# Will this change to a Trainium2 kernel pass its check?

The kernel runs 4 model parts in a row (aimv2, gmlpb, mamba370, rnnt) on the 8 cores of one Trainium2 chip. It is written with Tile and Bass and kept as a source tree under src/, which a build step joins into one file. The check builds it, runs it in the instruction-level simulator with the race detector on, and compares the outputs with a reference. The source before the change passes.

## The change

~~~diff
--- a/src/gmlpb/dense_out.py
+++ b/src/gmlpb/dense_out.py
@@ -47,7 +47,7 @@
         drive.bias_columns(k)
         Feed(rest_sums(k, k.bank[0], 0, 2)).drain()
         summed = pe.n
-        last = warm(k, k.bank[4], 1, 64)
+        last = warm(k, k.bank[4], 4)
         k.pool(nc.gpsimd.memset(k["pre"][:, :, 0:4], 0.0))
         rest_out(k, k.bank[0], summed, "x1_1")
         finished(k, ["bank0", "bank1", "bank3", "bank5", "bank6", "bank7"], (pe, summed), (dve, dve.n), (k.act, copied))
--- a/src/mamba370/partial.py
+++ b/src/mamba370/partial.py
@@ -1,6 +1,6 @@
 from src.common.dims import ALU
 from src.common.vectors import column
-BANKS = ((3, "F0"), (1, "Uz1"), (2, "Uz0"), (7, "vd"))
+BANKS = ((5, "X2"), (1, "Uz1"), (2, "Uz0"), (7, "vd"))
 class Partial:
     def __init__(self, k, s):
         self.k, self.s = k, s
--- a/src/mamba370/sequence.py
+++ b/src/mamba370/sequence.py
@@ -1,10 +1,13 @@
+from src.aimv2.down import rest_out, rest_sums
 from src.common.dims import LN_EXP
 from src.common.lanes import Steps
+from src.common.pe import Feed
 from src.common.section import behind, finished, section
 from src.mamba370 import link, steps
 from src.mamba370.mix import Mix
 from src.mamba370.partial import Partial
 from src.mamba370.project import Project, in_order
+from src.rnnt import drive, loop
 from src.rnnt.loads import biases
 EXP = "exp_and_others"
 def sequence(k):
@@ -85,16 +88,30 @@
         p.silu("z0")
         mix.finish(0)
         nc.scalar.preload_act_table_set(LN_EXP)
-        mix.join(3)
+        s.need(nc.tensor, "behind")
+        rest = Feed(rest_sums(k, bank[0], 2, 4))
+        rest.drain()
+        summed = k.pe.n
         for t in range(4):
             part.product(t, 0)
+        mix.join(3)
         mix.product(3)
+        s.need(nc.tensor, "F0", "X3")
+        drive.biases(k, "rz")
+        loop.early(k, loop.R, loop.Z)
         mix.finish(1)
+        s.need(nc.tensor, "F1")
+        drive.biases(k, "n")
+        loop.early(k, loop.N)
+        opened = k.pe.n
         for t in range(4):
             part.product(t, 1)
             part.out(t, *(act if t % 2 else dve))
-        for b, name in ((1, "O1"), (4, "F1"), (5, "X2"), (6, "X3")):
-            finished(k, f"bank{b}", s.at[name])
+        rest_out(k, bank[0], summed, "x1_1")
+        finished(k, ["bank3", "bank4", "bank6"], (k.pe, opened))
+        finished(k, "bank0", (k.dve, k.dve.n))
+        for t, b in enumerate((5, 1, 2, 7)):
+            finished(k, f"bank{b}", s.at[f"O{t}"])
         finished(k, ["dtap", "dskip"], s.at["K1"])
         finished(k, "gfull", s.at["wo"])
         finished(k, "pre", s.at["C0"])
--- a/src/rnnt/drive.py
+++ b/src/rnnt/drive.py
@@ -1,12 +1,13 @@
 from src.common.dims import A
 from src.common.pe import mm
 from src.common.vectors import column
-GATES = (("r", 0, 4), ("n", 2, 5), ("z", 1, 6))
+GATES = (("r", 0, 3), ("n", 2, 4), ("z", 1, 6))
 def sums(k, bank):
     return k.bank[bank][:, 0:4 * A].rearrange("p (t a) -> p t a", t=4)
-def biases(k):
-    for _, gate, bank in GATES:
-        mm(k, sums(k, bank), k["ident"][:], k["rbias"][:, 4 * gate:4 * gate + 4].unsqueeze(2).to_broadcast([128, 4, A]), True)
+def biases(k, names):
+    for name, gate, bank in GATES:
+        if name in names:
+            mm(k, sums(k, bank), k["ident"][:], k["rbias"][:, 4 * gate:4 * gate + 4].unsqueeze(2).to_broadcast([128, 4, A]), True)
 def bias_columns(k):
     return k.dve(k.nc.vector.tensor_copy(k["rbias"][:], column(k, "rnnt_b_in", 12)))
 def drive(k, ready):
--- a/src/rnnt/last.py
+++ b/src/rnnt/last.py
@@ -9,17 +9,14 @@
 def last(k):
     nc = k.nc
     with section(k, "last"):
-        drive.biases(k)
-        first_n = loop.early(k)
-        rest = Feed(rest_sums(k, k.bank[0], 2, 22))
-        rest.take()
+        rest = Feed(rest_sums(k, k.bank[0], 4, 22))
         padded = k.pool(nc.gpsimd.memset(k["trC"][:], 0.0))
         gained = own.gained(k)
         product = Feed(own.w_out(k, gained, k.bank[2]))
-        product.take(2)
-        own.squares(k, gained, 0, k.bank[3])
         product.take()
-        scale = own.scale(k, own.squares(k, gained, 1, k.bank[3]), k.bank[3])
+        own.squares(k, gained, 0, k.bank[1])
+        product.take()
+        scale = own.scale(k, own.squares(k, gained, 1, k.bank[1]), k.bank[1])
         product.drain()
         nc.scalar.preload_act_table_set(SIGMOID)
         ready = own.add(k, scale, k.bank[2], k.pe.n, "y2T0")
@@ -33,7 +30,7 @@
             if i in (0, 7):
                 at["rows"] = own.rows(k, at.get("second", ready), k.bank[2], f"y2T{i // 7}")
             if i in (4, 5):
-                at["sums"] = own.add_up(k, i - 4, k.bank[3])
+                at["sums"] = own.add_up(k, i - 4, k.bank[1])
             rest.take(REST[i])
             if i == 9:
                 at["rest"] = k.pe.n
@@ -46,10 +43,10 @@
             if i in (0, 7):
                 own.rows_out(k, at["rows"], k.bank[2], i // 7)
             if i == 5:
-                at["second"] = own.add(k, scale, k.bank[3], at["sums"], "y2T1")
+                at["second"] = own.add(k, scale, k.bank[1], at["sums"], "y2T1")
             if i == 9:
                 rest_out(k, k.bank[0], at["rest"], "y0_1")
-        end = loop.loop(k, driven, first_n, between, after)
+        end = loop.loop(k, driven, between, after)
         nc.scalar.preload_act_table_set(LN_EXP)
         end = mlp.mlp(k, end)
         finished(k, "y3", (k.dve, end))
--- a/src/rnnt/loop.py
+++ b/src/rnnt/loop.py
@@ -1,11 +1,11 @@
-from src.common.dims import ACT, ALU, SEQ, STEPS
+from src.common.dims import A, ACT, ALU, SEQ, STEPS
 from src.common.pe import flip, mm
 from src.rnnt import drive
-R, N, Z, DRIVE_N = 4, 1, 6, 5
+R, N, Z = 3, 4, 6
 BACK = ((R, 0), (N, 2), (Z, 1))
 def _sums(k, bank, i):
     if bank == N:
-        return k.bank[N][:, 0:4 * SEQ].rearrange("p (t b) -> p t b", t=4)
+        return k.bank[N][:, 4 * A + 4 * SEQ * i:4 * A + 4 * SEQ * (i + 1)].rearrange("p (t b) -> p t b", t=4)
     return _slot(drive.sums(k, bank), i)
 def _slot(t, i):
     return t[:, :, SEQ * i:SEQ * i + SEQ]
@@ -13,7 +13,7 @@
     out = _sums(k, bank, i)
     for t in range(4):
         for kt in range(4):
-            last = mm(k, out[:, t], k[f"rback{kt // 2}"][:, kt % 2, gate, 128 * t:128 * t + 128], state[:, kt, :], bank == N and t == kt == 0, kt == 3)
+            last = mm(k, out[:, t], k[f"rback{kt // 2}"][:, kt % 2, gate, 128 * t:128 * t + 128], state[:, kt, :], False, kt == 3)
     return k.pe(last)
 def first(k, bank):
     nc, dve = k.nc, k.dve
@@ -21,13 +21,15 @@
     k.pe.hold(nc.vector, c)
     dve(nc.vector.tensor_copy(k["h0T"][:], view))
     return dve(nc.vector.tensor_copy(k["state0"][:], view))
-def early(k):
+def early(k, *banks):
     k.stream.ready(k.nc.tensor, "rback0", "rback1")
-    return {bank: _back(k, bank, gate, k["h0T"], 0) for bank, gate in BACK}[N]
-def loop(k, driven, first_n, between, after):
+    for bank, gate in BACK:
+        if bank in banks:
+            _back(k, bank, gate, k["h0T"], 0)
+def loop(k, driven, between, after):
     nc, pe, act, dve = k.nc, k.pe, k.act, k.dve
     rg, zg, ng, rn, rn2, gap, part = (k[n] for n in ("rg", "zg", "ng", "rn", "rn2", "gap", "part"))
-    done, moved = {R: driven["r"], N: max(first_n, driven["n"]), Z: driven["z"]}, 0
+    done, moved = {R: driven["r"], N: driven["n"], Z: driven["z"]}, 0
     for i in range(STEPS):
         old, new = k[f"state{i % 2}"], k[f"state{1 - i % 2}"]
         if i:
@@ -39,7 +41,7 @@
         pe.hold(nc.vector, done[N])
         dve(nc.vector.tensor_tensor(rn[:], rg[:], _sums(k, N, i), ALU.mult))
         dve.hold(nc.vector)
-        c = dve(nc.vector.tensor_tensor(rn2[:], rn[:], _sums(k, DRIVE_N, i), ALU.add))
+        c = dve(nc.vector.tensor_tensor(rn2[:], rn[:], _slot(drive.sums(k, N), i), ALU.add))
         dve.hold(nc.scalar, c)
         c = act(nc.scalar.activation(ng[:], rn2[:], ACT.Tanh))
         pe.hold(nc.scalar, done[Z])
~~~

## Review

The change moves RNN-T bank assignments, the early matmuls and several finished records. This read of src/mamba370/sequence.py is to show which events and banks the section uses at its start, and what stands before the moved lines.

~~~text
$ cat -n src/mamba370/sequence.py | sed -n '1,80p'
1	from src.common.dims import LN_EXP
2	from src.common.lanes import Steps
3	from src.common.section import behind, finished, section
4	from src.mamba370 import link, steps
5	from src.mamba370.mix import Mix
6	from src.mamba370.partial import Partial
7	from src.mamba370.project import Project, in_order
8	from src.rnnt.loads import biases
9	EXP = "exp_and_others"
10	def sequence(k):
11	    nc, bank = k.nc, k.bank
12	    act, dve = (nc.scalar, k.act), (nc.vector, k.dve)
13	    with section(k, "mamba_sequence"):
14	        s = Steps(k)
15	        p, mix, part = Project(k, s), Mix(k, s, bank[5:7]), Partial(k, s)
16	        in_order(k, s)
17	        s.need(nc.sync, "in4")
18	        k.stream.issue("rin1")
19	        rows = biases(k, k.io[0])
20	        p.dense("3", bank[1])
21	        steps.sizes(k, s, bank[7])
22	        part.gain()
23	        p.evac("3", *dve)
24	        p.dense("2", bank[2])
25	        steps.logs(k, s, bank[7])
26	        nc.scalar.preload_act_table_set(EXP)
27	        p.dense("0", bank[0])
28	        p.evac("2", *dve)
29	        steps.softplus(k, s)
30	        steps.run(k, s, bank[7])
31	        p.dense("1", bank[1], "E3")
32	        p.evac("0", *act)
33	        steps.parts(k, s, bank[7])
34	        steps.rows(k, s, bank[7])
35	        p.evac("1", *act)
36	        p.conv("2", bank[3])
37	        steps.rows_out(k, s, bank[7])
38	        p.conv("3", bank[4])
39	        p.tanh("2")
40	        mix.spread(0)
41	        p.silu("2")
42	        mix.spread(1)
43	        p.tanh("3")
44	        mix.cut(0)
45	        p.conv("1", bank[3], "U2")
46	        p.silu("3")
47	        mix.near(0)
48	        mix.cut(1)
49	        p.conv("0", bank[4], "U3")
50	        p.tanh("1")
51	        mix.near(1)
52	        link.links(k, s, [bank[2], bank[0], bank[7]])
53	        p.silu("1")
54	        p.tanh("0")
55	        p.dense("z1", bank[1], "E1")
56	        link.diagonal(k, s)
57	        mix.far(0)
58	        p.silu("0")
59	        link.behind(k, s)
60	        mix.acc = bank[3:5]
61	        mix.spread(2)
62	        mix.skip(0, "U1")
63	        link.turn_values(k, s, bank[7], "behind")
64	        mix.far(1)
65	        mix.cut(2)
66	        mix.join(0)
67	        mix.spread(3)
68	        mix.skip(1, "U0")
69	        p.dense("z0", bank[2], "behind")
70	        k.stream.release("wf", k.pe, k.pe.n)
71	        p.tanh("z1")
72	        link.values(k, s, bank[7])
73	        mix.near(2)
74	        mix.product(0)
75	        mix.cut(3)
76	        mix.join(1)
77	        mix.far(2)
78	        mix.product(1)
79	        p.silu("z1")
80	        p.tanh("z0")
~~~

Lines 1 to 80 show the section up to tanh z0, with bank0 given to dense 0 and to link.links. This read is to show the remaining lines of the section and its finished records.

~~~text
$ cat -n src/mamba370/sequence.py | sed -n '80,130p'
80	        p.tanh("z0")
81	        mix.near(3)
82	        mix.join(2)
83	        mix.far(3)
84	        mix.product(2)
85	        p.silu("z0")
86	        mix.finish(0)
87	        nc.scalar.preload_act_table_set(LN_EXP)
88	        mix.join(3)
89	        for t in range(4):
90	            part.product(t, 0)
91	        mix.product(3)
92	        mix.finish(1)
93	        for t in range(4):
94	            part.product(t, 1)
95	            part.out(t, *(act if t % 2 else dve))
96	        for b, name in ((1, "O1"), (4, "F1"), (5, "X2"), (6, "X3")):
97	            finished(k, f"bank{b}", s.at[name])
98	        finished(k, ["dtap", "dskip"], s.at["K1"])
99	        finished(k, "gfull", s.at["wo"])
100	        finished(k, "pre", s.at["C0"])
101	        finished(k, "u", s.at["K1"])
102	        finished(k, [f"th{n}" for n in range(4)], s.at["Uz0"])
103	        finished(k, "bmd", (k.io[0], rows))
104	        for f in range(2):
105	            finished(k, f"send5_{f}", s.at[f"F{f}"])
106	            finished(k, f"sendb_{f}", s.at[f"O{2 * f}"], s.at[f"O{2 * f + 1}"])
107	        k.stream.release("mwos", *s.at["Y3"])
108	        behind(k)
~~~

This read of src/mamba370/partial.py is to show which events product and out wait for and what they write.

~~~text
$ cat -n src/mamba370/partial.py | sed -n '1,60p'
1	from src.common.dims import ALU
2	from src.common.vectors import column
3	BANKS = ((3, "F0"), (1, "Uz1"), (2, "Uz0"), (7, "vd"))
4	class Partial:
5	    def __init__(self, k, s):
6	        self.k, self.s = k, s
7	    def gain(self):
8	        k, g = self.k, self.k.nc.gpsimd
9	        self.s.need(g, "dt")
10	        for f in range(2):
11	            cols = column(k, "mamba370_g_o", 16).rearrange("p (c f) -> p f c", f=2)[:, f]
12	            g.tensor_copy(k["gfull"][:, f], cols.unsqueeze(2).to_broadcast([128, 8, 64]))
13	        k.stream.ready(g, "mwos")
14	        for f in range(2):
15	            last = g.tensor_scalar(k["mwos"][:, f], k["mwos"][:, f], column(k, "own_g_o", 2)[:, f:f + 1], None, ALU.mult)
16	        self.s.mark("wo", k.pool, last)
17	    def product(self, t, f):
18	        k, s, nc = self.k, self.s, self.k.nc
19	        number, reader = BANKS[t]
20	        s.need(nc.tensor, "wo", reader)
21	        s.need(nc.tensor, f"F{f}")
22	        last = nc.tensor.matmul(k.bank[number][:], k["mwos"][:, f, 128 * t:128 * t + 128], k[f"send5_{f}"][:].rearrange("p c l -> p (c l)"), start=f == 0, stop=f == 1)
23	        s.mark(f"Y{t}", k.pe, last)
24	    def out(self, t, engine, lane):
25	        k, s = self.k, self.s
26	        s.need(engine, f"Y{t}")
27	        copy = engine.copy if engine is k.nc.scalar else engine.tensor_copy
28	        s.mark(f"O{t}", lane, copy(k[f"sendb_{t // 2}"][:, :, t % 2, :], k.bank[BANKS[t][0]][:].rearrange("p (c l) -> p c l", c=8)))
~~~

This read of src/mamba370/mix.py is to show who writes and reads banks 3 to 6 and where F0, F1, X2 and X3 are recorded.

~~~text
$ cat -n src/mamba370/mix.py | sed -n '1,80p'
1	from src.common.dims import ACT, ALU
2	from src.mamba370.config import BEHIND, BLOCKS, HEAD
3	from src.mamba370.project import cores, time
4	class Mix:
5	    def __init__(self, k, s, banks):
6	        self.k, self.s, self.banks, self.acc = k, s, banks, None
7	    def spread(self, h):
8	        k, s = self.k, self.s
9	        s.need(k.nc.tensor, "rows", *([f"X{h - 2}"] if h > 1 else []))
10	        s.mark(f"S{h}", k.pe, k.nc.tensor.matmul(self.banks[h % 2][:], k["heads"][:, h:h + 1].to_broadcast([12, 128]), k["run3"][:], start=True, stop=True))
11	    def cut(self, h):
12	        k, s = self.k, self.s
13	        s.need(k.nc.vector, f"S{h}", "columns", *([f"D{h - 2}"] if h > 1 else []))
14	        bank = self.banks[h % 2][:].rearrange("p (a t) -> p a t", a=4)
15	        s.mark(f"M{h}", k.dve, k.nc.vector.tensor_tensor(k[f"dg{h % 2}"][:], bank, k["runt"][:, :, h].unsqueeze(2).to_broadcast([128, 4, 128]), ALU.min))
16	    def near(self, h):
17	        k, s, rc = self.k, self.s, self.k["runc"]
18	        s.need(k.nc.scalar, f"M{h}", "columns", *([f"J{h - 2}"] if h > 1 else []))
19	        for a in range(4):
20	            last = k.nc.scalar.activation(k[f"fd{h % 2}"][:, 128 * a:128 * a + 128], k[f"dg{h % 2}"][:, a, :], ACT.Exp, bias=rc[:, a, h:h + 1])
21	        s.mark(f"D{h}", k.act, last)
22	    def far(self, h):
23	        k, s, rc = self.k, self.s, self.k["runc"]
24	        s.need(k.nc.scalar, f"M{h}")
25	        for a, (lo, cols) in enumerate(BEHIND):
26	            last = k.nc.scalar.activation(k[f"fd{h % 2}"][:, BLOCKS + lo:BLOCKS + lo + cols], self.banks[h % 2][:, 128 * a + 128:512], ACT.Exp, bias=rc[:, a, h:h + 1])
27	        s.mark(f"X{h}", k.act, last)
28	    def join(self, h):
29	        k, s = self.k, self.s
30	        s.need(k.nc.vector, f"X{h}", "diagonal", "behind", *([f"R{h - 2}"] if h > 1 else []))
31	        s.mark(f"J{h}", k.dve, k.nc.vector.tensor_tensor(k[f"lt{h % 2}"][:], k[f"fd{h % 2}"][:], k["gt"][:], ALU.mult))
32	    def skip(self, f, *after):
33	        k, s = self.k, self.s
34	        s.need(k.nc.tensor, f"U{f}", *after)
35	        s.mark(f"K{f}", k.pe, k.nc.tensor.matmul(self.acc[f][:], k["dskip"][:, f, :], k["u"][:, f, :], start=True, stop=False, skip_group_check=True))
36	    def product(self, h):
37	        k, s, nc, i = self.k, self.s, self.k.nc, h % 2
38	        out = self.acc[h // 2][HEAD * i:HEAD * i + HEAD, :]
39	        s.need(nc.tensor, f"J{h}", "vd")
40	        for a in range(4):
41	            last = nc.tensor.matmul(out[:, 128 * a:128 * a + 128], k["vd"][:, a, h, :], k[f"lt{i}"][:, 128 * a:128 * a + 128], start=False, stop=a == 3, skip_group_check=True)
42	            if a < 3:
43	                lo, cols = BEHIND[a]
44	                last = nc.tensor.matmul(out[:, 128 * a + 128:512], k["vd"][:, a, h, :], k[f"lt{i}"][:, BLOCKS + lo:BLOCKS + lo + cols], start=False, stop=False, skip_group_check=True)
45	        s.mark(f"R{h}", k.pe, last)
46	    def finish(self, f):
47	        k, s = self.k, self.s
48	        send = k[f"send5_{f}"][:].rearrange("p c l -> p (c l)")
49	        s.need(k.nc.vector, f"R{2 * f}", f"R{2 * f + 1}", f"Uz{f}")
50	        for out, mix, gate in zip(cores(send), time(self.acc[f][:]), cores(k["zs"][:, f, :])):
51	            last = k.nc.vector.tensor_tensor(out, mix, gate, ALU.mult)
52	        s.mark(f"F{f}", k.dve, last)
~~~

F0 closes bank3, F1 closes bank4, and X2 and X3 close banks 5 and 6 for their Mix readers. The readiness of rback0 and rback1 is open, as are bank0's content and zero-region starts. Where in src/ are stream pieces issued, and where is the Stream class?

~~~text
$ grep -rnE 'stream\.(issue|release|ready)|class Stream|rin[01]|GATES' src
src/aimv2/down.py:10:        k.stream.ready(nc.tensor, f"down{n}{f // 8}")
src/aimv2/down.py:28:            k.stream.ready(nc.tensor, f"down{n}{f // 8}")
src/aimv2/down.py:37:            k.stream.release(f"down{n}{j}", k.pe, k.pe.n)
src/aimv2/project.py:12:            k.stream.ready(nc.tensor, f"wo{h // 4}")
src/aimv2/project.py:28:                k.stream.release(f"wo{j}", k.pe, c)
src/aimv2/dense.py:16:        k.stream.issue("wout0")
src/aimv2/dense.py:23:        k.stream.issue("wpg")
src/aimv2/dense.py:40:                k.stream.issue(ISSUE[g])
src/aimv2/attention.py:43:        k.stream.issue("gate4")
src/aimv2/attention.py:96:        k.stream.issue("gu5")
src/aimv2/gate_up.py:20:            k.stream.ready(k.nc.tensor, name)
src/aimv2/gate_up.py:28:                k.stream.release(f"{m}{f // 4}", k.pe, k.pe.n)
src/aimv2/gate_up.py:30:                k.stream.release("gu5", k.pe, k.pe.n)
src/schedule.py:14:         *gmlpb_loads.W_IN, *aimv2_loads.DOWN[1][:2], gmlpb_loads.W_OUT[1], aimv2_loads.DOWN[1][2], mamba_loads.W_OUT[2], *mamba_loads.W_OUT[:2], *rnnt_loads.GATES[2:],
src/schedule.py:15:         *rnnt_loads.GATES[:2], *rnnt_loads.DENSE]
src/common/stream.py:4:class Stream:
src/gmlpb/dense_in.py:31:        k.stream.ready(nc.tensor, name)
src/gmlpb/dense_in.py:53:            k.stream.ready(nc.tensor, *[name for name, *_ in pieces])
src/gmlpb/dense_in.py:61:        k.stream.release(f"win{j}", pe, pe.n)
src/gmlpb/dense_out.py:14:        k.stream.ready(nc.tensor, "wout0", "wout1")
src/gmlpb/dense_out.py:26:                k.stream.issue("down12")
src/gmlpb/dense_out.py:33:            k.stream.release(f"wout{h}", pe, c)
src/gmlpb/offset.py:6:    k.stream.ready(nc.scalar, name)
src/gmlpb/offset.py:18:        k.stream.release(f"wp{h}", k.pool, c)
src/gmlpb/position.py:8:        k.stream.ready(g, name)
src/gmlpb/position.py:14:            k.stream.release(name, k.pool, c)
src/gmlpb/spatial.py:23:                        k.stream.issue("wout1")
src/mamba370/partial.py:13:        k.stream.ready(g, "mwos")
src/mamba370/sequence.py:18:        k.stream.issue("rin1")
src/mamba370/sequence.py:70:        k.stream.release("wf", k.pe, k.pe.n)
src/mamba370/sequence.py:107:        k.stream.release("mwos", *s.at["Y3"])
src/mamba370/own.py:37:    k.stream.ready(k.nc.tensor, "mwo0", "mwo1")
src/mamba370/own.py:48:                        k.stream.release(f"mwo{h}", k.pe, k.pe.n)
src/mamba370/weights.py:11:    k.stream.ready(nc.vector, name)
src/mamba370/weights.py:19:    k.stream.release(name, dve, dve(last), last=part > 0)
src/rnnt/drive.py:4:GATES = (("r", 0, 4), ("n", 2, 5), ("z", 1, 6))
src/rnnt/drive.py:8:    for _, gate, bank in GATES:
src/rnnt/drive.py:14:    k.stream.ready(nc.tensor, "rin0", "rin1")
src/rnnt/drive.py:17:    for name, gate, bank in GATES:
src/rnnt/drive.py:24:        k.stream.release(f"rin{h}", pe, pe.n)
(48 lines in all)
~~~

The drive stage now adds into banks 3, 4 and 6. Which holds and start flags does src/rnnt/drive.py give them?

~~~text
$ cat -n src/rnnt/drive.py | sed -n '1,40p'
1	from src.common.dims import A
2	from src.common.pe import mm
3	from src.common.vectors import column
4	GATES = (("r", 0, 4), ("n", 2, 5), ("z", 1, 6))
5	def sums(k, bank):
6	    return k.bank[bank][:, 0:4 * A].rearrange("p (t a) -> p t a", t=4)
7	def biases(k):
8	    for _, gate, bank in GATES:
9	        mm(k, sums(k, bank), k["ident"][:], k["rbias"][:, 4 * gate:4 * gate + 4].unsqueeze(2).to_broadcast([128, 4, A]), True)
10	def bias_columns(k):
11	    return k.dve(k.nc.vector.tensor_copy(k["rbias"][:], column(k, "rnnt_b_in", 12)))
12	def drive(k, ready):
13	    nc, pe, xT = k.nc, k.pe, k["y2T0"]
14	    k.stream.ready(nc.tensor, "rin0", "rin1")
15	    k.dve.hold(nc.tensor, ready)
16	    done = {}
17	    for name, gate, bank in GATES:
18	        out = sums(k, bank)
19	        for t in range(4):
20	            for kt in range(4):
21	                last = mm(k, out[:, t], k[f"rin{kt // 2}"][:, kt % 2, gate, 128 * t:128 * t + 128], xT[:, kt, 0:A], False, kt == 3)
22	        done[name] = pe(last)
23	    for h in range(2):
24	        k.stream.release(f"rin{h}", pe, pe.n)
25	    return done
~~~

The loop now occupies banks 3, 4 and 6 up to the last step, and bank1 serves own. Which banks does src/rnnt/mlp.py use, above all its early part?

~~~text
$ cat -n src/rnnt/mlp.py | sed -n '1,70p'
1	from src.common.dims import ACT, ALU, SEQ, STEPS
2	from src.common.pe import mm, warm
3	from src.common.norms import rstd
4	from src.common.vectors import column
5	from src.rnnt.config import DIM, EARLY
6	def _input(k):
7	    return k.bank[7][:, 0:256].rearrange("p (j t) -> p j t", j=4)
8	def _trail(k, lo, hi, last):
9	    for j in range(4):
10	        for kt in range(4):
11	            out = mm(k, _input(k)[:, j, lo:hi], k["rwo"][:, kt, 128 * j:128 * j + 128], k["trC"][:, kt, lo:hi], False, last and kt == 3)
12	    return k.pe(out)
13	def early(k, ready):
14	    k.dve.hold(k.nc.tensor, ready)
15	    k.stream.ready(k.nc.tensor, "rwo")
16	    mm(k, _input(k), k["ident"][:], k["y2T0"][:], True)
17	    _trail(k, 0, EARLY, False)
18	def norm(k, c):
19	    nc, pe, act, dve = k.nc, k.pe, k.act, k.dve
20	    x, wide = _input(k), lambda t: t.unsqueeze(1).to_broadcast([128, 4, 64])
21	    bo = column(k, "rnnt_b_o", 4).unsqueeze(2).to_broadcast([128, 4, 64])
22	    warm(k, k.bank[2], 1)
23	    pe.hold(nc.vector, c)
24	    c = dve(nc.vector.tensor_tensor(k["rxb"][:], x, bo, ALU.add))
25	    dve(nc.vector.tensor_tensor(k["x3"][:], x, bo, ALU.add))
26	    dve.hold(nc.tensor, c)
27	    for j in range(4):
28	        last = nc.tensor.matmul(k.bank[1][:, 0:64], k["ones"][:], k["rxb"][:, j, :], start=j == 0, stop=j == 3)
29	    c = pe(last)
30	    warm(k, k.bank[2], 3)
31	    pe.hold(nc.vector, c)
32	    dve.hold(nc.vector)
33	    c = dve(nc.vector.scalar_tensor_tensor(k["xc"][:], wide(k.bank[1][:, 0:64]), -1 / DIM, k["x3"][:], ALU.mult, ALU.add))
34	    dve.hold(nc.scalar, c)
35	    squared = act(nc.scalar.activation(k["xsq"][:], k["xc"][:], ACT.Square))
36	    low = dve(nc.vector.tensor_tensor(k["xlo"][:], k["x3"][:], k["rxb"][:], ALU.subtract))
37	    dve.hold(nc.vector, c)
38	    for j in range(4):
39	        gained = dve(nc.vector.tensor_scalar(k["xg"][:, j], k["xc"][:, j], column(k, "rnnt_g_m", 4)[:, j:j + 1], None, ALU.mult))
40	    act.hold(nc.tensor, squared)
41	    for j in range(4):
42	        last = nc.tensor.matmul(k.bank[0][:, 0:64], k["ones"][:], k["xsq"][:, j, :], start=j == 0, stop=j == 3)
43	    c = pe(last)
44	    act.hold(nc.vector, rstd(k, k["xrs"][:], k.bank[0][:, 0:64], [(pe, c)], 1 / DIM))
45	    for j in range(2):
46	        _rows(k, j, slice(0, 256), k["ones"][64:65, 0:64], k["bmd"][64:65, 256 * j:256 * j + 256], True)
47	    dve.hold(nc.tensor, low)
48	    for part in ("rxb", "xlo"):
49	        for j in range(4):
50	            _rows(k, j // 2, slice(128 * (j % 2), 128 * (j % 2) + 128), k[part][:, j, :], k["ident"][:], False)
51	    warm(k, k.bank[2], 2)
52	    dve.hold(nc.vector, gained)
53	    g, b = k["xg"], column(k, "rnnt_b_m", 4)
54	    dve(nc.vector.tensor_tensor(g[:], g[:], wide(k["xrs"][:]), ALU.mult))
55	    dve.hold(nc.vector)
56	    for j in range(4):
57	        c = dve(nc.vector.tensor_scalar(k["rhT"][:, j], g[:, j], b[:, j:j + 1], None, ALU.add))
58	    return c
59	def up(k, ready):
60	    nc, pe, act, dve, bias = k.nc, k.pe, k.act, k.dve, column(k, "rnnt_b_mup", 16)
61	    k.stream.ready(nc.tensor, "rup0", "rup1", "rdn0", "rdn1")
62	    done = []
63	    for g in range(4):
64	        bank = k.bank[2 + g]
65	        for i in range(4):
66	            f = 4 * g + i
67	            for kt in range(4):
68	                dve.hold(nc.tensor, ready - 3 + kt)
69	                last = nc.tensor.matmul(bank[:, 64 * i:64 * i + 64], k[f"rup{f // 8}"][:, kt, 128 * (f % 8):128 * (f % 8) + 128], k["rhT"][:, kt], start=kt == 0, stop=kt == 3)
70	        c = pe(last)
~~~

The slots of rback0 and rback1 are open. How does src/common/stream.py issue loads, wait for slots and count arrivals?

~~~text
$ cat -n src/common/stream.py | sed -n '1,80p'
1	from src.common.arena import RING, SLOT, SLOTS
2	from src.common.lanes import Lane
3	from src.common.section import finished
4	class Stream:
5	    def __init__(self, k, loads, slots):
6	        self.k, self.loads, self.next = k, loads, 0
7	        self.lane = [Lane(k.tc, f"slot{s}") for s in range(SLOTS + 1)]
8	        self.slot = {load[0]: s for load, s in zip(loads, slots, strict=True)}
9	        self.holder, self.freed = {}, set()
10	        self.credit, self.arrival = {}, {}
11	        k.lanes += self.lane
12	        k.loose |= set(self.lane)
13	    def restart(self):
14	        self.credit, self.arrival = {}, {}
15	    def take(self, engine):
16	        name, shape, _ = self.loads[self.next]
17	        s = self.slot[name]
18	        old = self.holder.get(s)
19	        assert old is None or old in self.freed, f"{name} would overwrite {old}, which is still in use"
20	        for lane, count in self.credit.pop(s, ()):
21	            lane.hold(engine, count)
22	        self.holder[s] = name
23	        self.next += 1
24	        return self.k.place(name, RING + SLOT * s, shape)
25	    def issue(self, upto):
26	        k = self.k
27	        while upto not in self.holder.values() or self.holder[self.slot[upto]] != upto:
28	            name, _, parts = self.loads[self.next]
29	            t, lane = self.take(k.nc.sync), self.lane[self.slot[name]]
30	            for where, src in parts(k):
31	                lane.dma(k.nc.sync.dma_start(out=t[where], in_=src))
32	            self.arrival[name] = lane.n
33	            finished(k, name, (lane, lane.n))
34	    def ready(self, engine, *names):
35	        for name in names:
36	            if name in self.arrival:
37	                self.lane[self.slot[name]].hold(engine, self.arrival[name])
38	    def release(self, name, lane, count, last=True):
39	        s = self.slot[name]
40	        arrived = [(self.lane[s], self.arrival[name])] if name in self.arrival else []
41	        finished(self.k, name, *arrived, (lane, count))
42	        if last:
43	            self.credit[s] = ((lane, count),)
44	            self.freed.add(name)
~~~

The position of each piece in LOADS decides its slot. How does src/rnnt/loads.py name and count its pieces?

~~~text
$ grep -rnE . src/rnnt/loads.py
1:ALL = slice(None)
2:def _gates(name, h):
3:    return lambda k: [((ALL, ALL, g), k.ins[name][256 * h:256 * h + 256, 512 * g:512 * g + 512].rearrange("(k p) n -> p k n", p=128)) for g in range(3)]
4:def _plain(name, lo, n, k0, k1):
5:    return lambda k: [((ALL, ALL, slice(c, c + 256)), k.ins[name][k0:k1, lo + c:lo + c + 256].rearrange("(k p) n -> p k n", p=128)) for c in range(0, n, 256)]
6:GATES = [(f"rin{h}", [128, 2, 3, 512], _gates("rnnt_w_in", h)) for h in range(2)]
7:GATES += [(f"rback{h}", [128, 2, 3, 512], _gates("rnnt_w_back", h)) for h in range(2)]
8:DENSE = [("rwo", [128, 4, 512], _plain("rnnt_w_o", 0, 512, 0, 512))]
9:DENSE += [(f"rup{h}", [128, 4, 1024], _plain("rnnt_w_mup", 1024 * h, 1024, 0, 512)) for h in range(2)]
10:DENSE += [(f"rdn{h}", [128, 8, 512], _plain("rnnt_w_mdown", 0, 512, 1024 * h, 1024 * h + 1024)) for h in range(2)]
11:def biases(k, lane):
12:    return lane.dma(k.nc.sync.dma_start(out=k["bmd"][64:65, :], in_=k.ins["rnnt_b_mdown"].unsqueeze(0)))
~~~

The bank0 hazard depends on the last reader of bank0 before the new sums. What does src/mamba370/link.py order around the behind event?

~~~text
$ cat -n src/mamba370/link.py | sed -n '1,80p'
1	from src.common.dims import ALU, BF16
2	from src.mamba370.config import BEHIND, BLOCKS, T
3	def links(k, s, banks):
4	    nc = k.nc
5	    s.places = ((banks[0], 0), (banks[1], 0), (banks[2], 0), (banks[1], 384))
6	    s.need(nc.tensor, "U2", "U3")
7	    for a, (bank, at) in enumerate(s.places):
8	        t0 = 128 * a
9	        s.mark(f"L{a}", k.pe, nc.tensor.matmul(bank[:, at:at + T - t0], k["u"][:, 2, t0:t0 + 128], k["u"][:, 3, t0:T], start=True, stop=True))
10	def diagonal(k, s):
11	    s.need(k.nc.vector, "L3")
12	    for a, (bank, at) in enumerate(s.places):
13	        last = k.nc.vector.tensor_tensor(k["gt"][:, 128 * a:128 * a + 128], bank[:, at:at + 128], k["causal"][:], ALU.mult)
14	    s.mark("diagonal", k.dve, last)
15	def behind(k, s):
16	    s.need(k.nc.scalar, "diagonal")
17	    for a in range(3):
18	        bank, at = s.places[a]
19	        lo, n = BEHIND[a]
20	        last = k.nc.scalar.copy(k["gt"][:, BLOCKS + lo:BLOCKS + lo + n], bank[:, at + 128:at + 128 + n])
21	    s.mark("behind", k.act, last)
22	def turn_values(k, s, bank, *after):
23	    nc, ps = k.nc, bank[:].bitcast(BF16)
24	    s.need(nc.tensor, "U0", "U1", *after)
25	    for r in range(4):
26	        for f in range(2):
27	            last = nc.tensor.transpose(ps[:, 256 * r + 128 * f:256 * r + 128 * f + 128], k["u"][:, f, 128 * r:128 * r + 128], k["ident"][:])
28	    s.mark("V", k.pe, last)
29	def values(k, s, bank):
30	    nc = k.nc
31	    s.need(nc.vector, "V", "dtc")
32	    dt = k["dtc"][:].rearrange("p r h -> p (r h)").unsqueeze(2).to_broadcast([128, 16, 64])
33	    s.mark("vd", k.dve, nc.vector.tensor_tensor(k["vd"][:].rearrange("p r h e -> p (r h) e"), bank[:].bitcast(BF16).rearrange("p (g e) -> p g e", e=64), dt, ALU.mult))
~~~

The N slots end at 4*A + 4*SEQ*STEPS columns. What are A, SEQ and STEPS in src/common/dims.py, and how are the banks declared?

~~~text
$ grep -rnE '(^|[ ,(])(A|SEQ|STEPS|AB|D|ABC)(,.*)? = |bank = |"bank|bank\{' src
src/aimv2/dense.py:76:            finished(k, f"bank{b}", (k.act, c))
src/aimv2/dense.py:77:        finished(k, ["bank4", "bank6"], (k.dve, end))
src/aimv2/dense.py:78:        finished(k, ["bank5", "bank7"], turned)
src/aimv2/scores.py:6:        self.k, self.s, self.banks, self.turn, self.bank = k, s, banks, 0, {}
src/aimv2/scores.py:15:        bank = self.take(f"M{t}_{j}", f"R{t}_{j}")
src/aimv2/scores.py:34:        bank = self.take(f"CP{b}", f"CN{b}")
src/common/kit.py:11:            self.k.used[f"bank{b}"] = self.k.arena.bank[b]
src/common/kit.py:18:        self.bank = Banks(self)
src/common/arena.py:17:        self.bank = [nc.alloc_psum_tensor(f"bank{b}", [128, 512], F32) for b in range(8)]
src/common/dims.py:6:STEPS, SEQ = 10, 6
src/common/dims.py:7:A, B, C, D = 60, 4, 32, 64
src/common/dims.py:8:AB, ABC, OWN = A + B, A + B + C, A + B + C + D
src/gmlpb/dense_out.py:53:        finished(k, ["bank0", "bank1", "bank3", "bank5", "bank6", "bank7"], (pe, summed), (dve, dve.n), (k.act, copied))
src/gmlpb/dense_out.py:54:        finished(k, "bank4", (pe, last))
src/gmlpb/spatial.py:30:            finished(k, f"bank{BANKS[i]}", copied[i])
src/gmlpb/spatial.py:40:        finished(k, "bank7", (pe, sums[1]))
src/mamba370/mix.py:14:        bank = self.banks[h % 2][:].rearrange("p (a t) -> p a t", a=4)
src/mamba370/sequence.py:11:    nc, bank = k.nc, k.bank
src/mamba370/sequence.py:97:            finished(k, f"bank{b}", s.at[name])
src/rnnt/mlp.py:64:        bank = k.bank[2 + g]
src/rnnt/mlp.py:87:    nc, pe, dve, bank = k.nc, k.pe, k.dve, k.bank[6]
~~~

Printed values give A 60, SEQ 6, STEPS 10: N ends at 240 + 240 = 480 of 512 columns. N slots of steps 1 to 9 rely on the start flag of the bias matmul. What does docs/ say of the start flag and the zero region?

~~~text
$ grep -rnE 'start=|zero region|pending|start flag|accumulat' docs
(library or docs, not printed)
~~~

On TRN2, docs/trainium-docs/engines/06-advanced-details.md says, the start flag of a matmul resets the written bits, not the data, of the 2 KiB bank that holds its output, within the 32-partition quadrants it writes. No printed line shows the SBUF offset of the Mamba tiles. Does the check agree that the moved early matmuls, the bank swaps and the finished records hold?

## Verdict

1. The change moves bias and early recurrent matmuls and two down tiles into mamba_sequence, and puts R in bank3, N in bank4.
2. Bank waits: bank3 waits F0 and bank6 X3 before the rz biases; bank4 waits F1. Partial bank5 waits X2, which follows M2 (mix.py 24). Bank0's readers in link.py end at behind, which the tensor engine needs.
3. Weights: rback is issued by issue("rin1") in this section, so arrival is set and ready holds the tensor engine (stream.py 32 to 37).
4. N layout: 4*60 + 4*6*10 = 480 of 512 columns. The bias start clears the written bits of the bank, so later slots overwrite, then add.
5. Records: O0 to O3 follow Y0 to Y3; opened follows F0, X3 and F1; bank0 ends with the last dve count.
6. The weightiest risk is the N slots sharing one bank across sections; start clears once and nothing restarts bank4 before mlp.up, so it comes out safe. SBUF life of h0T, rbias and x1_1 was not read for every overlap, but the old last section used them later; this stays likely safe, not closed.

Forecast: passes.

## The check

~~~text
tile_stack_aimv2_gmlpb_mamba370_rnnt.py: 52 modules, 2265 lines
Relative error of output 0 in the simulator: 3.594e-03
Relative error of output 1 in the simulator: 5.473e-03
Relative error of output 2 in the simulator: 7.301e-03
Relative error of output 3 in the simulator: 8.547e-03
1 passed
~~~

## What the pass rests on

The check passed with relative errors from 3.594e-03 to 8.547e-03, so the forecast of a pass held. The safety of bank4 rests on the new F1 wait before the n biases. Does the race detector report an access to bank4 when that wait alone is gone?

The wait on F1 orders the vector engine's read of acc[1], which is bank4, in mix.finish(1) before the tensor engine restarts bank4 with the n bias matmul. Without it the tensor engine passes straight from the biases and early matmuls of R and Z to bank4; the next wait on F1 stands only in part.product(0, 1), after the write. The bias write and the gated read would then have no order, and the kernel should fail with a data race on bank4.

~~~diff
--- a/src/mamba370/sequence.py
+++ b/src/mamba370/sequence.py
@@ -100,7 +100,6 @@
         drive.biases(k, "rz")
         loop.early(k, loop.R, loop.Z)
         mix.finish(1)
-        s.need(nc.tensor, "F1")
         drive.biases(k, "n")
         loop.early(k, loop.N)
         opened = k.pe.n
~~~

The build should succeed, and the run should stop with a RaceCondition on bank4 between the tensor engine's n bias matmul in src/rnnt/drive.py and the vector engine's tensor_tensor in Mix.finish in src/mamba370/mix.py.

~~~text
tile_stack_aimv2_gmlpb_mamba370_rnnt.py: 52 modules, 2264 lines
E   concourse.bass_interp.WorkerRaceCondition: Worker process crashed during simulation: 1 (exit code 1), 2 (exit code 1), 3 (exit code 1), 4 (exit code 1), 5 (exit code 1), 6 (exit code 1), 7 (exit code 1), 8 (exit code 1)
E   Worker 1 raised bass_rust.PsumBankConflict: PSUM bank conflict (core 0): PE WRITE(bank4) and the earlier DVE READ(bank4) both use PSUM bank 4, partitions 0-31, and nothing orders them: the earlier instruction is DVE instruction #233 and engine PE is only synchronized with DVE instructions through #232. Two engines may not access one 2048-byte PSUM bank within the same 32-partition quadrant at the same time, reads included and whether or not their bytes overlap (here partitions 0-127 on DVE and 0-127 on PE): the bank is one single-ported RAM per partition and the hardware does not arbitrate. On trn2 the NEFF runs to completion and NRT reports TRAINIUM_NC_ERROR_TYPE_PSUM_COLLISION (NRT_EXEC_COMPLETED_WITH_ERR, code 1004), a colliding read can return corrupted data and a colliding Activation or DVE write is mostly dropped; measured for every pairing of a PE write, an Activation read or write and a DVE read or write in one block, clean across quadrants and across banks. Order the two with a semaphore wait, or put them on different banks. (neuron-cc's scheduler fences such pairs, in a
E   Prior Instruction I-3872 : DVE TensorTensor wait:S[pe]>=221 out=[dt.bfloat16@timed_kernel/send5_1_3869_set:[[512, 128], [64, 8], [1, 60]]] in=[dt.float32@bank4_set:[[512, 128], [6, 8], [48, 10], [1, 6]], dt.bfloat16@timed_kernel/zs_3778_set+512:[[1024, 128], [64, 8], [1, 60]]] op=AluOpType.mult  layer=timed_kernel
E   Current Instruction I-3874 :  PE Matmult out=[dt.float32@bank4_set:[[512, 128], [1, 240]]] in=[dt.bfloat16@timed_kernel/rbias_2654_set+8:[[12, 128], [1, 4], [0, 60]], dt.bfloat16@timed_kernel/ident_103_set:[[128, 128], [1, 128]]] start_tensor_calc=True stop_tensor_calc=False tile_size=(128, 128) tile_position=(0, 0)  layer=timed_kernel
E   Prior READ AP: PhysicalAccessPattern(ap=[[512, 128], [6, 8], [48, 10], [1, 6]], offset=0, dtype=dt.float32, dynamic_ap_info=None, memref='bank4', memsetref='bank4_set', shape_register=None, bass_ap=None)
E   Current WRITE AP: PhysicalAccessPattern(ap=[[512, 128], [1, 240]], offset=0, dtype=dt.float32, dynamic_ap_info=None, memref='bank4', memsetref='bank4_set', shape_register=None, bass_ap=None)
E   Prior Instruction Traceback:
E     File "test_sim_stack_aimv2_gmlpb_mamba370_rnnt.py", line 1161, in test_tile_stack_aimv2_gmlpb_mamba370_rnnt
E       _rtest()
E     File "test_sim_stack_aimv2_gmlpb_mamba370_rnnt.py", line 867, in test_tile_stack_aimv2_gmlpb_mamba370_rnnt
E       _ret = tile_stack_aimv2_gmlpb_mamba370_rnnt_kernel(tc, ins, outs)
E     File "src/main.py:26, in tile_stack_aimv2_gmlpb_mamba370_rnnt_kernel
E       schedule__run(k)
E     File "src/schedule.py:37, in schedule__run
E       mamba370_sequence__sequence(k)
E     File "src/mamba370/sequence.py:102, in mamba370_sequence__sequence
E       mix.finish(1)
E     File "src/mamba370/mix.py:51, in finish
E       last = k.nc.vector.tensor_tensor(out, mix, gate, common_dims__ALU.mult)
E   Current Instruction Traceback:
E     File "test_sim_stack_aimv2_gmlpb_mamba370_rnnt.py", line 1161, in test_tile_stack_aimv2_gmlpb_mamba370_rnnt
E       _rtest()
E     File "test_sim_stack_aimv2_gmlpb_mamba370_rnnt.py", line 867, in test_tile_stack_aimv2_gmlpb_mamba370_rnnt
E       _ret = tile_stack_aimv2_gmlpb_mamba370_rnnt_kernel(tc, ins, outs)
E     File "src/main.py:26, in tile_stack_aimv2_gmlpb_mamba370_rnnt_kernel
E       schedule__run(k)
E     File "src/schedule.py:37, in schedule__run
E       mamba370_sequence__sequence(k)
E     File "src/mamba370/sequence.py:103, in mamba370_sequence__sequence
E       rnnt_drive__biases(k, "n")
E     File "src/rnnt/drive.py:10, in rnnt_drive__biases
E       common_pe__mm(k, rnnt_drive__sums(k, bank), k["ident"][:], k["rbias"][:, 4 * gate:4 * gate + 4].unsqueeze(2).to_broadcast([128, 4, common_dims__A]), True)
E     File "src/common/pe.py:3, in common_pe__mm
E       return k.nc.tensor.matmul(out, lhsT, rhs, start=start, stop=stop, skip_group_check=True)
E   (The other workers' errors are in this exception's `raised`, and on stderr.)
1 failed
~~~

## Why

In src/mamba370/sequence.py the changed kernel makes the tensor engine wait on F1, marked on the dve lane by Mix.finish(1), before drive.biases(k, "n") writes bank4. That orders the vector engine's read of bank4 ahead of the write. The changed kernel passed. With this wait alone removed, worker 1 raised PsumBankConflict: PE was synchronized with DVE instructions through #232, and the read was #233. The runs do not isolate the waits on F0 and X3, the readiness of rback0 and rback1, or the N slots in bank4.

In these kernels, reusing bank4 for gate biases held with F1 waited on before the n biases, and, before the change, with bank4 recorded finished at F1 and the r biases in section last; it failed where the n biases followed finish(1) without that wait.

Read before the verdict: src/mamba370/sequence.py:1-80, src/mamba370/sequence.py:80-130, src/mamba370/partial.py:1-60, src/mamba370/mix.py:1-80, src/rnnt/drive.py:1-40, src/rnnt/mlp.py:1-70, src/common/stream.py:1-80, src/mamba370/link.py:1-80.
